# Will this change to a Trainium2 kernel pass its check?

The kernel runs 3 model parts in a row (falcon3, mt5d, qwen306) on the 8 cores of one Trainium2 chip. It is written with Tile and Bass and kept as a source tree under src/, which a build step joins into one file. The check builds it, runs it in the instruction-level simulator with the race detector on, and compares the outputs with a reference. The source before the change passes.

## The change

~~~diff
--- a/src/common/norm.py
+++ b/src/common/norm.py
@@ -13,15 +13,18 @@
         env.nc.tensor.matmul(out, lhsT=env.sb["ones"][:], rhs=part, start=i == 0, stop=i == len(parts) - 1)
 def apply_norm(env, out, xg, r, K, T):
     env.nc.vector.tensor_tensor(out, xg, r.unsqueeze(1).to_broadcast([128, K, T]), ALU.mult)
-def norm(env, out, x, gain, K, T, width, tmp, bank):
+def begin_norm(env, x, gain, K, T, tmp):
     nc = env.nc
     nc.scalar.activation(tmp["sq"], x, mybir.ActivationFunctionType.Square)
     nc.vector.tensor_tensor(tmp["xg"], x, gain.unsqueeze(2).to_broadcast([128, K, T]), ALU.mult)
-    yield 0, 0.3 + K * T / 1200
+def norm(env, out, K, T, width, tmp, bank):
     ps = env.ps.tile([128, T], F32, bank, "norm")
     column_sums(env, ps[:], [tmp["sq"][:, k, :] for k in range(K)])
     inv_rms(env, tmp["r"], ps[:], width)
-    yield cost(K, T), 0.65 + T / 600
-    apply_norm(env, out, tmp["xg"], tmp["r"], K, T)
-    yield 0, 0.25 + K * T / 900
+    yield cost(K, T), 0.6 + T / 600
+    cut = K // 2 if T > 64 else K
+    for lo, hi in ((0, cut), (cut, K)):
+        if lo < hi:
+            apply_norm(env, out[:, lo:hi, :], tmp["xg"][:, lo:hi, :], tmp["r"], hi - lo, T)
+    yield 0, 0.25 + cut * T / 900
 
--- a/src/common/softmax.py
+++ b/src/common/softmax.py
@@ -3,19 +3,23 @@
 ACT = mybir.ActivationFunctionType
 AX = mybir.AxisListType
 BIG = 3.0e38
-def softmax(env, probs, scores, stats, n):
-    env.nc.vector.tensor_reduce(stats[:, 0:1], scores, AX.X, ALU.max, negate=True)
+def softmax(env, parts, n):
+    for _, scores, stats in parts:
+        env.nc.vector.tensor_reduce(stats[:, 0:1], scores, AX.X, ALU.max, negate=True)
     yield 0, 0.2 + n / 900
-    yield from _finish(env, probs, scores, stats, 1.0, n)
-def masked_softmax(env, probs, scores, mask, negated, stats, n):
-    env.nc.vector.tensor_tensor_reduce(negated, scores, mask, -1.0, BIG, ALU.add, ALU.min, stats[:, 0:1])
+    yield from _finish(env, [(probs, scores, stats) for probs, scores, stats in parts], 1.0, n)
+def masked_softmax(env, parts, mask, n):
+    for _, scores, stats, negated in parts:
+        env.nc.vector.tensor_tensor_reduce(negated, scores, mask, -1.0, BIG, ALU.add, ALU.min, stats[:, 0:1])
     yield 0, 0.3 + n / 900
-    yield from _finish(env, probs, negated, stats, -1.0, n)
-def _finish(env, probs, scores, stats, sign, n):
+    yield from _finish(env, [(probs, negated, stats) for probs, _, stats, negated in parts], -1.0, n)
+def _finish(env, parts, sign, n):
     nc = env.nc
-    nc.scalar.activation(probs, scores, ACT.Exp, bias=stats[:, 0:1], scale=sign, accum_out=stats[:, 1:2])
-    yield 0, 0.35 + n / 1200
-    nc.vector.reciprocal(stats[:, 2:3], stats[:, 1:2])
-    nc.vector.tensor_scalar(probs, probs, stats[:, 2:3], None, ALU.mult)
-    yield 0, 0.4 + n / 1500
+    for probs, scores, stats in parts:
+        nc.scalar.activation(probs, scores, ACT.Exp, bias=stats[:, 0:1], scale=sign, accum_out=stats[:, 1:2])
+    yield 0, 0.3 + n / 1200
+    for probs, _, stats in parts:
+        nc.vector.reciprocal(stats[:, 2:3], stats[:, 1:2])
+        nc.vector.tensor_scalar(probs, probs, stats[:, 2:3], None, ALU.mult)
+        yield 0, 0.3 + n / 1500
 
--- a/src/falcon3/attention.py
+++ b/src/falcon3/attention.py
@@ -10,7 +10,7 @@
         nc.tensor.matmul(s[:], lhsT=sb["f_qk"][:, e, 0, rows], rhs=sb["f_qk"][:, e, 1, 0:keys], start=e == 0, stop=False)
     nc.tensor.matmul(s[:, rows], lhsT=sb["ident"][:], rhs=sb["f_mask"][:], start=False, stop=True)
     yield 0.5, 0.2
-    yield from softmax(env, sb[f"f_p{h}"][:], s[:], sb["f_stat"][:, 4 + 4 * h : 7 + 4 * h], keys)
+    yield from softmax(env, [(sb[f"f_p{h}"][:], s[:], sb["f_stat"][:, 4 + 4 * h : 7 + 4 * h])], keys)
     pt = env.ps.tile([128, h + 1, 128], BF16, 6, "pt")
     for k in range(h + 1):
         transpose(env, pt[:, k, :], sb[f"f_p{h}"][:, k * 128 : (k + 1) * 128])
--- a/src/falcon3/ffn.py
+++ b/src/falcon3/ffn.py
@@ -53,6 +53,7 @@
         if i >= 2:
             yield f"hid_{b.name}{i - 2}"
         yield from hidden(env, b, i, grain)
+    env.weaver.signal(f"hidden_{b.name}")
 def down_part(env, b, after_tiles=None):
     yield f"hid_{b.name}{c.HT // 2 - 1}"
     exchange.open(env, f"y0s_{b.name}", f"f_yall_{b.name}")
--- a/src/mt5d/attention.py
+++ b/src/mt5d/attention.py
@@ -1,15 +1,17 @@
 from concourse import mybir
 from src.common import exchange, gains
 from src.common.arena import BF16, F32
-from src.common.norm import norm
+from src.common.norm import begin_norm, norm
 from src.common.pe import cost, mm_group, transpose
 from src.common.softmax import masked_softmax, softmax
 from src.mt5d import config as c
 ALU = mybir.AluOpType
-def normed(env, b, x, gain, bank):
+def begin_normed(env, b, x, gain, lo, hi):
+    tmp = {name: env.sb[f"m_{name}_{b.name}"][:, lo:hi, :] for name in ("sq", "xg")}
+    begin_norm(env, x[:, lo:hi, :], gains.of(env, gain)[:, lo:hi], hi - lo, b.n, tmp)
+def normed(env, b, bank):
     tmp = {name: env.sb[f"m_{name}_{b.name}"][:] for name in ("sq", "xg", "r")}
-    out = env.sb[f"m_h_{b.name}"][:]
-    yield from norm(env, out, x, gains.of(env, gain), c.K, b.n, c.D, tmp, bank)
+    yield from norm(env, env.sb[f"m_h_{b.name}"][:], c.K, b.n, c.D, tmp, bank)
 def query_groups(env, b, w, out):
     own = env.ds(env.half_pe * b.w, b.w) if b.split else slice(0, b.n)
     for m, at in enumerate(c.TILES):
@@ -79,7 +81,7 @@
     env.weaver.signal(f"m{i}_{b.name}", 7.0)
     env.weaver.signal(f"sent:m{i}_{b.name}")
     yield cost(3 * n, b.w), 0
-def projected(env, b, i, w, x, out, banks):
+def projected(env, b, i, w, x, out, gain, banks):
     nc, sb = env.nc, env.sb
     yield f"m{i}_{b.name}"
     if not b.split:
@@ -95,27 +97,30 @@
             mm_group(nc, target, [(sb[f"{w}{m}"][:, g, cols], mix[:, g, m, 0:halves]) for m in range(2) for g in range(c.G)])
             yield cost(8, b.n), 0
         nc.vector.tensor_tensor(out[:, lo:hi, :], y[:], x[:, lo:hi, :], ALU.add)
-    yield 0, 0.3 + 0.002 * b.n
+        begin_normed(env, b, out, gain, lo, hi)
+    yield 0, 0.7 + 0.003 * b.n
 def self_attention(env, b, banks):
     sb, s_ = env.sb, b.name
     exchange.open(env, f"m0_{s_}", f"m_mixall0_{s_}")
     x0 = sb[b.x0][:]
-    yield from normed(env, b, x0, "mt5d_g_a", banks[0])
+    begin_normed(env, b, x0, "mt5d_g_a", 0, c.K)
+    yield 0, 0.3 + 0.006 * b.n
+    yield from normed(env, b, banks[0])
     yield "loaded:m_wv"
     yield project_self(env, b, banks), 0.4
     parts = scores(env, b, sb[f"m_k_{s_}"], b.n, banks[:2])
     yield cost(3, b.n), 0.1
     neg, stat, p, mask = (sb[f"{name}_{s_}"] for name in ("m_neg", "m_stat", "m_ps", "m_mask"))
     window = env.ds((1 - env.half_dve) * b.w, b.n) if b.split else slice(0, b.n)
-    for i, part in enumerate(parts):
-        yield from masked_softmax(env, p[:, i, 0 : b.n], part, mask[:, window], neg[:, i, :], stat[:, i, :], b.n)
+    work = [(p[:, i, 0 : b.n], part, stat[:, i, :], neg[:, i, :]) for i, part in enumerate(parts)]
+    yield from masked_softmax(env, work, mask[:, window], b.n)
     yield from mixed(env, b, 0, p, [sb[f"m_v_{s_}"][:, i, :] for i in range(len(b.tiles))], banks)
     yield "loaded:m_wo1"
-    yield from projected(env, b, 0, "m_wo", x0, sb[f"m_x1_{s_}"][:], banks)
+    yield from projected(env, b, 0, "m_wo", x0, sb[f"m_x1_{s_}"][:], "mt5d_g_c", banks)
 def cross_attention(env, b, banks):
     sb, s_ = env.sb, b.name
     exchange.open(env, f"m1_{s_}", f"m_mixall1_{s_}")
-    yield from normed(env, b, sb[f"m_x1_{s_}"][:], "mt5d_g_c", banks[0])
+    yield from normed(env, b, banks[0])
     yield "loaded:m_wcq"
     ps = env.ps.tile([128, 2, b.w], F32, banks[2], "q")
     query_groups(env, b, "m_wcq", ps)
@@ -125,9 +130,8 @@
     parts = scores(env, b, sb["m_kc"], c.S, banks[:2])
     yield 1.0 + 0.2 * b.slots, 0.1
     stat, p = sb[f"m_stat_{s_}"], sb[f"m_pc_{s_}"]
-    for i, part in enumerate(parts):
-        yield from softmax(env, p[:, i, :], part, stat[:, 3 + i, :], c.S)
+    yield from softmax(env, [(p[:, i, :], part, stat[:, 3 + i, :]) for i, part in enumerate(parts)], c.S)
     yield from mixed(env, b, 1, p, [sb["m_vc"][:, k, :] for k in range(c.SK)], banks)
     yield "loaded:m_wco1"
-    yield from projected(env, b, 1, "m_wco", sb[f"m_x1_{s_}"], sb[f"m_x2_{s_}"][:], banks)
+    yield from projected(env, b, 1, "m_wco", sb[f"m_x1_{s_}"], sb[f"m_x2_{s_}"][:], "mt5d_g_m", banks)
 
--- a/src/mt5d/ffn.py
+++ b/src/mt5d/ffn.py
@@ -9,7 +9,7 @@
 ALU = mybir.AluOpType
 def shares(env, b, banks):
     nc, sb, s = env.nc, env.sb, b.name
-    yield from normed(env, b, sb[f"m_x2_{s}"][:], "mt5d_g_m", banks[0])
+    yield from normed(env, b, banks[0])
     yield "loaded:m_wd"
     parts = []
     for i, w in enumerate(("m_wg", "m_wu")):
--- a/src/qwen306/attention.py
+++ b/src/qwen306/attention.py
@@ -1,7 +1,7 @@
 from concourse import mybir
 from src.common import gains
 from src.common.arena import BF16, F32
-from src.common.norm import inv_rms, norm
+from src.common.norm import begin_norm, inv_rms, norm
 from src.common.pe import cost, mm_group, transpose
 from src.common.softmax import softmax
 from src.qwen306 import config as c
@@ -9,7 +9,9 @@
 ACT = mybir.ActivationFunctionType
 def normed(env, x, gain, bank):
     tmp = {name: env.sb["q_" + name][:] for name in ("sq", "xg", "r")}
-    yield from norm(env, env.sb["q_h"][:], x, gains.of(env, gain), c.K, c.B, c.D, tmp, bank)
+    begin_norm(env, x, gains.of(env, gain), c.K, c.B, tmp)
+    yield 0, 0.4
+    yield from norm(env, env.sb["q_h"][:], c.K, c.B, c.D, tmp, bank)
 def project(env, bank):
     nc, sb = env.nc, env.sb
     yield "loaded:q_wv"
@@ -47,7 +49,7 @@
     nc.tensor.matmul(new, lhsT=sb["q_qf"][:].rearrange("p c n -> p (c n)"), rhs=sb["q_kx"][:], start=True, stop=False)
     nc.tensor.matmul(new, lhsT=sb["q_maskT"][:], rhs=sb["ident"][0 : c.B, 0 : c.B], start=False, stop=True)
     yield 2.4, 0.2
-    yield from softmax(env, sb["q_p"][:], s[:, 0 : c.COLS], sb["q_stat"][:], c.COLS)
+    yield from softmax(env, [(sb["q_p"][:], s[:, 0 : c.COLS], sb["q_stat"][:])], c.COLS)
     yield "loaded:q_v3"
     pt = env.ps.tile([128, 5, 128], BF16, bank, "pt")
     for k in range(5):
--- a/src/schedule.py
+++ b/src/schedule.py
@@ -19,7 +19,7 @@
     cache.prepare(env)
 def first_block(env):
     exchange.open(env, "s0", "m_firstall")
-    yield from ffn.hidden_part(env, f.BLOCKS[0])
+    yield "hidden_a"
     yield from ffn.down_part(env, f.BLOCKS[0], after_tiles=m_tasks.send_first)
 def keys(env):
     yield "loaded:q_kn0"
@@ -34,12 +34,13 @@
     env.weaver.run([
         ("front", f_tasks.front(env, early)),
         ("project0", f_tasks.project(env, 0)),
-        ("ffn_a", first_block(env)),
+        ("hidden_a", ffn.hidden_part(env, a)),
         ("project1", f_tasks.project(env, 1)),
+        ("hidden_b", ffn.hidden_part(env, b, grain=8)),
+        ("down_a", first_block(env)),
         ("short", m_tasks.short(env, (6, 7, 6))),
         ("qwen306", q_tasks.chain(env, 6)),
         ("memory", memory.task(env, 2)),
-        ("hidden_b", ffn.hidden_part(env, b, grain=8)),
         ("keys", keys(env)),
         ("reduce_a", output.reduce(env, a)),
         ("down_b", ffn.down_part(env, b)),
~~~

## Review

The diff moves hidden_part into its own task, adds a signal named hidden_a or hidden_b, and makes first_block wait for hidden_a. From the hunks of src/schedule.py and src/falcon3/ffn.py: which lines of src/ signal or wait on these names, and which lines define signal, run and the weaver that must order tasks with the same names?

~~~text
$ grep -rnE 'hidden_|first_block|down_part|def signal|def run|class Weaver|weaver\.|hid_' src
src/schedule.py:20:def first_block(env):
src/schedule.py:22:    yield from ffn.hidden_part(env, f.BLOCKS[0])
src/schedule.py:23:    yield from ffn.down_part(env, f.BLOCKS[0], after_tiles=m_tasks.send_first)
src/schedule.py:34:    env.weaver.run([
src/schedule.py:37:        ("ffn_a", first_block(env)),
src/schedule.py:42:        ("hidden_b", ffn.hidden_part(env, b, grain=8)),
src/schedule.py:45:        ("down_b", ffn.down_part(env, b)),
src/schedule.py:51:def run(tc, ins, outs):
src/qwen306/cache.py:35:    env.weaver.signal("keys")
src/qwen306/blocks.py:17:    env.weaver.signal(f"q{i}", 5.5)
src/common/stream.py:33:        self.free_at = max(self.free_at, env.weaver.now) + env.sizes[name] * 128 / RATE + pause
src/common/stream.py:34:        env.weaver.events[f"loaded:{name}"] = self.free_at + LATENCY
src/common/weave.py:1:class Weaver:
src/common/weave.py:4:    def signal(self, name, delay=0.0):
src/common/weave.py:20:    def run(self, tasks):
src/common/env.py:27:        return self.weaver.log, self.exchanges.taken
src/mt5d/plan.py:39:            Buf(f"m_hid_{s}", [128, 2, n], BF16),
src/mt5d/memory.py:27:    env.weaver.signal("memory")
src/mt5d/attention.py:79:    env.weaver.signal(f"m{i}_{b.name}", 7.0)
src/mt5d/attention.py:80:    env.weaver.signal(f"sent:m{i}_{b.name}")
src/mt5d/ffn.py:23:    yield from gelu_gate(env, sb[f"m_hid_{s}"][:], parts[0], parts[1], t, z, 2 * b.n)
src/mt5d/ffn.py:24:    hid, out = sb[f"m_hid_{s}"], sb[f"m_y_{s}"][:].rearrange("p r (k t) -> p k r t", k=c.K)
src/mt5d/ffn.py:41:    env.weaver.signal(f"m2_{s}", 6.0)
src/mt5d/ffn.py:47:    env.weaver.signal(f"m3_{s}", 6.0)
src/mt5d/tasks.py:23:    env.weaver.signal("s0", 9.0)
src/mt5d/tasks.py:42:    env.weaver.signal("m2_s", 6.0)
src/falcon3/output.py:17:    env.weaver.signal(f"y0g_{b.name}", 5.5)
src/falcon3/plan.py:47:            Buf(f"f_hid_{b.name}", [128, c.HT, b.n], BF16),
src/falcon3/attention.py:26:    env.weaver.signal(f"mix{h}", 7.5)
src/falcon3/ffn.py:33:    env.weaver.spawn(gate(env, b, i, ps))
src/falcon3/ffn.py:36:    yield from silu_gate(env, env.sb[f"f_hid_{b.name}"][:, 2 * i : 2 * i + 2, :], ps[:, 0:2, :], ps[:, 2:4, :], t, 2 * b.n)
src/falcon3/ffn.py:37:    env.weaver.signal(f"hid_{b.name}{i}")
src/falcon3/ffn.py:40:    hid = sb[f"f_hid_{b.name}"]
src/falcon3/ffn.py:48:def hidden_part(env, b, grain=16):
src/falcon3/ffn.py:54:            yield f"hid_{b.name}{i - 2}"
src/falcon3/ffn.py:56:def down_part(env, b, after_tiles=None):
src/falcon3/ffn.py:57:    yield f"hid_{b.name}{c.HT // 2 - 1}"
src/falcon3/ffn.py:66:    env.weaver.signal(f"y0s_{b.name}", 9.0)
src/falcon3/qkv.py:23:            env.weaver.signal(f"values{h}", 0.5)
src/falcon3/oproj.py:24:    env.weaver.signal(f"x1{h}", 9.0 + 4 * h)
(42 lines in all)
~~~

The result showed src/common/weave.py:1-20 defining Weaver, signal and run, and src/falcon3/ffn.py:33-57 spawning gates and waiting on hid names; two lines were cut off. Coming from those definitions: how does Weaver choose the next task, what happens when every task waits on an unsignalled name, and can a task share a name with an event?

~~~text
$ cat -n src/common/weave.py | sed -n '1,60p'
1	class Weaver:
2	    def __init__(self, env):
3	        self.env, self.now, self.step, self.events, self.log, self.taken = env, 0.0, 0, {}, [], set()
4	    def signal(self, name, delay=0.0):
5	        assert name not in self.events, name
6	        self.events[name] = None
7	        self._raised.append((name, delay))
8	    def unlock(self, name):
9	        self.taken.remove(name)
10	    def spawn(self, generator):
11	        self._spawned.append(generator)
12	    def ready_at(self, task):
13	        at = task["at"]
14	        if task["need"] is not None and task["need"].startswith("lock:"):
15	            at = float("inf") if task["need"][5:] in self.taken else at
16	        elif task["need"] is not None:
17	            when = self.events.get(task["need"])
18	            at = float("inf") if when is None else max(at, when)
19	        return at
20	    def run(self, tasks):
21	        live = [dict(name=name, gen=gen, at=0.0, need=None) for name, gen in tasks]
22	        while live:
23	            ready = [t for t in live if self.ready_at(t) <= self.now]
24	            if not ready:
25	                at = min(self.ready_at(t) for t in live)
26	                assert at < float("inf"), f"tasks wait for ever: {[(t['name'], t['need']) for t in live]}"
27	                self.now = at
28	                continue
29	            task = ready[0]
30	            if task["need"] is not None and task["need"].startswith("lock:"):
31	                self.taken.add(task["need"][5:])
32	            task["need"], self._raised, self._spawned = None, [], []
33	            self.step += 1
34	            self.env.begin(self.step)
35	            begun = self.now
36	            said = next(task["gen"], None)
37	            done = said is None
38	            said = said or (0.0, 0.0)
39	            if isinstance(said, str):
40	                task["need"] = said
41	            else:
42	                self.now += said[0]
43	                task["at"] = self.now + said[1]
44	            place = next((i for i, t in enumerate(live) if t is task), 0)
45	            for generator in self._spawned:
46	                live.insert(place, dict(name=task["name"] + "+", gen=generator, at=self.now, need=None))
47	            for name, delay in self._raised:
48	                self.events[name] = self.now + delay
49	            if done:
50	                live.remove(task)
51	            self.log.append((round(begun, 2), task["name"], said))
52	        return self.now
~~~

Weaver runs the first ready task in list order, moves its clock on when no task is ready yet, asserts if no live task has a finite time, and keeps event names apart from task names; env.begin receives each step number. The import of BF16 and F32 from src.common.arena in the diff points to the memory: how does the arena place buffers and decide when their bytes are free?

~~~text
$ cat -n src/common/arena.py | sed -n '1,70p'
1	from concourse import mybir
2	SBUF_BYTES = 207 * 1024
3	BANK = 2048
4	F32, BF16 = mybir.dt.float32, mybir.dt.bfloat16
5	WIDTH = {F32: 4, BF16: 2}
6	class Buf:
7	    def __init__(self, name, shape, dtype):
8	        self.name, self.shape, self.dtype = name, list(shape), dtype
9	        size = WIDTH[dtype]
10	        for n in shape[1:]:
11	            size *= n
12	        self.bytes = -(-size // 32) * 32
13	        self.offset = self.first = self.last = self.since = self.until = self.margin = None
14	def solve(bufs, slack=0.0):
15	    placed = []
16	    def apart(a, b):
17	        first, then = (a, b) if a.last < b.first else (b, a)
18	        margin = first.margin if first.margin > 5 else first.margin * slack
19	        return first.last < then.first and first.until + margin <= then.since
20	    for b in sorted(bufs, key=lambda b: (-b.bytes, b.first)):
21	        at = 0
22	        for o in sorted((o for o in placed if not apart(o, b)), key=lambda o: o.offset):
23	            if at + b.bytes <= o.offset:
24	                break
25	            at = max(at, o.offset + o.bytes)
26	        b.offset = at
27	        placed.append(b)
28	    return max(b.offset + b.bytes for b in placed)
29	def place(bufs, spans, clock, lent, loaded):
30	    used = [b for b in bufs if b.name in spans]
31	    for b in used:
32	        b.first, b.last = spans[b.name]
33	        b.since, b.until = clock[b.first], clock[b.last]
34	        b.margin = 12.0 if b.name in lent else 3.0
35	        if b.name in loaded:
36	            b.margin = 0.0
37	    for slack in (1.5, 1.0, 0.6, 0.3, 0.0):
38	        if solve(used, slack) <= SBUF_BYTES:
39	            return {b.name: b for b in used}
40	    raise AssertionError(f"SBUF plan needs {solve(used)} of {SBUF_BYTES} bytes")
41	class Arena:
42	    def __init__(self, pool, plan):
43	        self.pool, self.plan, self.tiles = pool, plan, {}
44	    def __getitem__(self, name):
45	        if name not in self.tiles:
46	            b = self.plan[name]
47	            self.tiles[name] = self.pool.tile(b.shape, b.dtype, name=name, offset=b.offset)
48	        return self.tiles[name]
49	class Banks:
50	    def __init__(self, pool):
51	        self.pool, self.count = pool, 0
52	    def tile(self, shape, dtype, bank, name="ps"):
53	        self.count += 1
54	        return self.pool.tile(list(shape), dtype, name=f"{name}_{self.count}", offset=bank * BANK)
~~~

The grep printed src/mt5d/plan.py:39 with m_hid, one of the mt5d buffers that sit beside m_sq, m_xg and m_r named in the attention hunk. Where are m_sq, m_xg, m_x1, m_h, m_neg and m_stat declared?

~~~text
$ cat -n src/mt5d/plan.py | sed -n '1,60p'
1	from src.common.arena import BF16, F32, Buf
2	from src.mt5d import config as c
3	def bufs():
4	    out = [
5	        Buf("m_mem0", [128, 3, c.D], BF16),
6	        Buf("m_mem1", [128, 2, c.D], BF16),
7	        Buf("m_memT", [128, c.K, c.S], BF16),
8	        Buf("m_kc", [128, 2, c.S], BF16),
9	        Buf("m_vc", [128, c.SK, c.HW], BF16),
10	        Buf("m_first", [128, 96], BF16),
11	        Buf("m_firstall", [128, 8, 96], BF16),
12	        Buf("m_x0_s", [128, c.K, 16], BF16),
13	        Buf("m_x0_w", [128, c.K, 192], BF16),
14	        Buf("m_wd", [128, 2, c.D], BF16),
15	    ]
16	    out += [Buf(name, [128, c.G, c.D], BF16) for name in ("m_wo0", "m_wo1", "m_wco0", "m_wco1")]
17	    out += [Buf(name, [128, c.K, c.HW], BF16) for name in ("m_wck", "m_wcv", "m_wq", "m_wk", "m_wv", "m_wcq")]
18	    out += [Buf(name, [128, c.K, c.OWN_FFN], BF16) for name in ("m_wg", "m_wu")]
19	    for b in c.BLOCKS.values():
20	        n, w, s, rows = b.n, b.w, b.name, b.width
21	        out += [
22	            Buf(f"m_mask_{s}", [rows, n + (w if b.split else 0)], BF16),
23	            Buf(f"m_h_{s}", [128, c.K, n], BF16),
24	            Buf(f"m_sq_{s}", [128, c.K, n], BF16),
25	            Buf(f"m_xg_{s}", [128, c.K, n], F32),
26	            Buf(f"m_r_{s}", [128, n], F32),
27	            Buf(f"m_x1_{s}", [128, c.K, n], F32),
28	            Buf(f"m_x2_{s}", [128, c.K, n], F32),
29	            Buf(f"m_q_{s}", [128, 2, 128], BF16),
30	            Buf(f"m_k_{s}", [128, 2, n], BF16),
31	            Buf(f"m_v_{s}", [128, len(b.tiles), c.HW], BF16),
32	            Buf(f"m_neg_{s}", [rows, b.slots, n], F32),
33	            Buf(f"m_stat_{s}", [rows, 6, 3], F32),
34	            Buf(f"m_ps_{s}", [rows, b.slots, b.pad], BF16),
35	            Buf(f"m_pc_{s}", [rows, b.slots, c.S], BF16),
36	            Buf(f"m_pt_{s}", [128, b.slots * c.SK, b.width], BF16),
37	            Buf(f"m_t_{s}", [128, 2, n], F32),
38	            Buf(f"m_z_{s}", [128, 2, n], F32),
39	            Buf(f"m_hid_{s}", [128, 2, n], BF16),
40	            Buf(f"m_y_{s}", [128, 8, c.K * b.part], BF16),
41	            Buf(f"m_yall_{s}", [128, 8, c.K * (b.part if b.split else 16)], BF16),
42	            Buf(f"m_y1_{s}", [128, c.K * b.part], BF16),
43	            Buf(f"m_y1all_{s}", [128, 8, c.K * b.part], BF16),
44	            Buf(f"m_y1t_{s}", [128, c.K, 8, b.part], BF16),
45	            Buf(f"m_y1n_{s}", [96, 2, c.D], BF16),
46	        ]
47	        for i in range(2):
48	            out += [Buf(f"m_mix{i}_{s}", [128, 2, w], BF16), Buf(f"m_mixall{i}_{s}", [128, 8, 2 * w], BF16)]
49	    return out
50	def loads(env):
51	    add, ins = env.stream.add, env.ins
52	    def tiles(name):
53	        return ins["mt5d_" + name].rearrange("(k p) n -> p k n", p=128)
54	    def rows(name, source):
55	        v = ins["mt5d_" + source].rearrange("(g q) n -> q g n", g=c.G)
56	        for i, at in enumerate(c.TILES):
57	            add(f"{name}{i}", v[at : at + 128], "mt5d")
58	    for buf, name in (("m_wq", "w_q"), ("m_wk", "w_k"), ("m_wv", "w_v")):
59	        add(buf, tiles(name), "mt5d")
60	    rows("m_wo", "w_o")
~~~

arena.py places each buffer by the first and last recorded step plus time margins, so a longer lifetime can move other offsets; plan.py gives m_sq, m_xg, m_x1 separate Buf entries. From the hunk of src/falcon3/ffn.py: which PSUM banks, tiles and locks do hidden, gate, hidden_part and down_part use?

~~~text
$ cat -n src/falcon3/ffn.py | sed -n '1,80p'
1	from concourse import mybir
2	from src.common import exchange
3	from src.common.arena import F32
4	from src.common.gate import silu_gate
5	from src.common.norm import column_sums, inv_rms
6	from src.common.pe import cost, mm_group
7	from src.falcon3 import config as c
8	from src.falcon3.plan import gate_up
9	ALU = mybir.AluOpType
10	def normed(env, h):
11	    nc, sb = env.nc, env.sb
12	    x, r = sb[f"f_xall{h}"], sb[f"f_r{h}"]
13	    ps = env.ps.tile([128, c.H], F32, 2, "r")
14	    column_sums(env, ps[:], [x[:, core, 2 * c.H : 3 * c.H] for core in range(8)])
15	    inv_rms(env, r[:], ps[:], c.D)
16	    yield cost(8, c.H), 0.9
17	    for k in range(0, c.KT, 2):
18	        src = x[:, k // 2, 0 : 2 * c.H].rearrange("p (m t) -> p m t", m=2)
19	        row = r[:].unsqueeze(1).to_broadcast([128, 2, c.H])
20	        (nc.gpsimd if k % 6 == 4 else nc.vector).tensor_tensor(sb[f"f_h{h}"][:, k : k + 2, :], src, row, ALU.mult)
21	        yield 0, 0.4
22	def hidden(env, b, i, grain):
23	    nc, sb = env.nc, env.sb
24	    x = sb[f"f_h{b.half}"]
25	    ps = env.ps.tile([128, 4, b.n], F32, b.banks[i % 2], "gu")
26	    for j in range(4):
27	        w, m = ("f_wg", "f_wu")[j // 2], (2 * i + j % 2) % 4
28	        cols = slice(m * 128, (m + 1) * 128)
29	        for k in range(c.KT):
30	            nc.tensor.matmul(ps[:, j, :], lhsT=gate_up(env, w, i // 2, k)[:, cols], rhs=x[:, k, :], start=k == 0, stop=k == c.KT - 1)
31	            if (k + 1) % grain == 0:
32	                yield cost(grain, b.n), 0
33	    env.weaver.spawn(gate(env, b, i, ps))
34	def gate(env, b, i, ps):
35	    t = env.sb[f"f_t_{b.name}"][:, i % 2]
36	    yield from silu_gate(env, env.sb[f"f_hid_{b.name}"][:, 2 * i : 2 * i + 2, :], ps[:, 0:2, :], ps[:, 2:4, :], t, 2 * b.n)
37	    env.weaver.signal(f"hid_{b.name}{i}")
38	def down(env, b, i):
39	    nc, sb = env.nc, env.sb
40	    hid = sb[f"f_hid_{b.name}"]
41	    y = sb[f"f_y_{b.name}"][:].rearrange("p r (m t) -> p (r m) t", m=2)
42	    ps = env.ps.tile([128, 4, b.n], F32, b.banks[i % 2], "down")
43	    for j in range(4):
44	        mm_group(nc, ps[:, j, :], [(sb[f"f_wd{i}"][:, k, j * 128 : j * 128 + 128], hid[:, k, :]) for k in range(c.HT)])
45	        if j == 3:
46	            (nc.vector.tensor_copy if i % 2 else nc.scalar.copy)(y[:, 4 * i : 4 * i + 4, :], ps[:])
47	        yield cost(c.HT, b.n), 0
48	def hidden_part(env, b, grain=16):
49	    yield f"x1{b.half}"
50	    yield from normed(env, b.half)
51	    for i in range(c.HT // 2):
52	        yield f"loaded:f_wu{i // 2}1"
53	        if i >= 2:
54	            yield f"hid_{b.name}{i - 2}"
55	        yield from hidden(env, b, i, grain)
56	def down_part(env, b, after_tiles=None):
57	    yield f"hid_{b.name}{c.HT // 2 - 1}"
58	    exchange.open(env, f"y0s_{b.name}", f"f_yall_{b.name}")
59	    for i in range(4):
60	        yield f"loaded:f_wd{i}"
61	        yield from down(env, b, i)
62	        if after_tiles and i == 1:
63	            yield 0, 0.3
64	            after_tiles(env)
65	    exchange.spread(env, f"y0s_{b.name}", env.sb[f"f_y_{b.name}"][:].rearrange("p r f -> p (r f)"))
66	    env.weaver.signal(f"y0s_{b.name}", 9.0)
~~~

The order also depends on the task list, which src/schedule.py:34-50 in the first grep pointed to. What is the full task list?

~~~text
$ cat -n src/schedule.py | sed -n '1,80p'
1	from src.common import consts, env as environment, exchange, gains
2	from src.falcon3 import config as f
3	from src.falcon3 import ffn, output
4	from src.falcon3 import plan as f_plan
5	from src.falcon3 import tasks as f_tasks
6	from src.mt5d import config as m
7	from src.mt5d import memory, prepare
8	from src.mt5d import plan as m_plan
9	from src.mt5d import tasks as m_tasks
10	from src.qwen306 import cache
11	from src.qwen306 import plan as q_plan
12	from src.qwen306 import tasks as q_tasks
13	DECLARED = ("f_mixall0", "f_mixall1", "f_xall0", "f_xall1")
14	def all_bufs():
15	    return consts.bufs() + gains.bufs() + f_plan.bufs() + m_plan.bufs() + q_plan.bufs()
16	def early(env):
17	    for b in m.BLOCKS.values():
18	        prepare.mask(env, b)
19	    cache.prepare(env)
20	def first_block(env):
21	    exchange.open(env, "s0", "m_firstall")
22	    yield from ffn.hidden_part(env, f.BLOCKS[0])
23	    yield from ffn.down_part(env, f.BLOCKS[0], after_tiles=m_tasks.send_first)
24	def keys(env):
25	    yield "loaded:q_kn0"
26	    cache.rope_matrix(env)
27	    yield from cache.keys(env, 2)
28	def play(env):
29	    m_plan.window_loads(env)
30	    f_plan.loads(env)
31	    m_plan.loads(env)
32	    q_plan.loads(env)
33	    a, b = f.BLOCKS
34	    env.weaver.run([
35	        ("front", f_tasks.front(env, early)),
36	        ("project0", f_tasks.project(env, 0)),
37	        ("ffn_a", first_block(env)),
38	        ("project1", f_tasks.project(env, 1)),
39	        ("short", m_tasks.short(env, (6, 7, 6))),
40	        ("qwen306", q_tasks.chain(env, 6)),
41	        ("memory", memory.task(env, 2)),
42	        ("hidden_b", ffn.hidden_part(env, b, grain=8)),
43	        ("keys", keys(env)),
44	        ("reduce_a", output.reduce(env, a)),
45	        ("down_b", ffn.down_part(env, b)),
46	        ("reduce_b", output.reduce(env, b)),
47	        ("whole", m_tasks.block(env, m.BLOCKS["w"], (0, 3, 2))),
48	        ("store_a", output.store(env, a)),
49	        ("store_b", output.store(env, b)),
50	    ])
51	def run(tc, ins, outs):
52	    with tc.manual_schedule():
53	        environment.perform(tc, ins, outs, all_bufs(), DECLARED, play)
~~~

Hazards named: (a) PSUM banks, since ffn.py:13 takes bank 2 for hidden_b's norm and now outranks memory, which schedule.py:41 gives bank 2; (b) hidden_b and down_a sharing b.banks; (c) SBUF lifetimes; (d) split reads of xg and scores. From ps.tile and the need "lock:" in weave.py: which banks, tiles and locks exist across src/?

~~~text
$ grep -rnE 'ps\.tile\(|lock:|unlock\(|banks=|Block\(|BLOCKS =|namedtuple|HT =|HT,|\bbanks?\b.*\(0|release' src
src/qwen306/attention.py:16:    ps = env.ps.tile([128, 512], F32, bank, "qkv")
src/qwen306/attention.py:23:    sums = env.ps.tile([128, 48], F32, bank + 1, "sums")
src/qwen306/attention.py:30:    turned = env.ps.tile([128, 48], F32, bank, "turned")
src/qwen306/attention.py:42:    s = env.ps.tile([128, 1024], F32, bank, "s")
src/qwen306/attention.py:52:    pt = env.ps.tile([128, 5, 128], BF16, bank, "pt")
src/qwen306/attention.py:60:    mix = env.ps.tile([128, 4, 16, 2], F32, bank + 1, "mix")
src/qwen306/cache.py:28:        ps = env.ps.tile([128, 2, c.ST, 128], BF16, bank, "kT")
src/qwen306/blocks.py:12:    y = env.ps.tile([128, c.K, c.B], F32, bank, "y")
src/qwen306/blocks.py:27:    gu = env.ps.tile([128, 6, c.B], F32, bank + 1, "gu")
src/qwen306/blocks.py:39:    ps = env.ps.tile([c.B, c.K, 128], BF16, bank, "out")
src/common/norm.py:21:    ps = env.ps.tile([128, T], F32, bank, "norm")
src/common/gains.py:21:    ps = env.ps.tile([128, TOTAL], BF16, bank, "gains")
src/common/weave.py:8:    def unlock(self, name):
src/common/weave.py:14:        if task["need"] is not None and task["need"].startswith("lock:"):
src/common/weave.py:30:            if task["need"] is not None and task["need"].startswith("lock:"):
src/common/exchange.py:14:            signal = self.cc.remote_sem_update_broadcast(word, release=[out])
src/common/exchange.py:32:    ps = env.ps.tile([rows, cols], F32, bank, name)
src/common/pe.py:11:    ps = env.ps.tile([128, 512], F32, bank, "warm")
src/mt5d/config.py:10:class Block:
src/mt5d/config.py:20:BLOCKS = {
src/mt5d/config.py:21:    "s": Block("s", 16, 16, ((0, 0, 64), (0, 64, 32), (0, 96, 32)), "m_x0_s"),
src/mt5d/config.py:22:    "w": Block("w", 192, 96, ((0, 0, 96), (1, 0, 96), (2, 0, 96)), "m_x0_w"),
src/mt5d/memory.py:8:        ps = env.ps.tile([128, c.K, 128], BF16, bank, "memT")
src/mt5d/memory.py:17:            ps = env.ps.tile([128, 320], F32, bank, "kc")
src/mt5d/memory.py:23:        ps = env.ps.tile([128, c.HW], F32, bank, "vc")
src/mt5d/attention.py:22:    q = env.ps.tile([128, 2, b.w], F32, banks[0], "q")
src/mt5d/attention.py:24:    k = env.ps.tile([128, 2, b.n], F32, banks[1], "k")
src/mt5d/attention.py:29:    pv = env.ps.tile([128, 2, c.HW], F32, banks[2], "v")
src/mt5d/attention.py:37:        tile = env.ps.tile([128, n], F32, banks[0], "s")
src/mt5d/attention.py:40:        views[0] = env.ps.tile([b.w, n], F32, banks[0], "s")
src/mt5d/attention.py:41:        views[1] = env.ps.tile([b.w, 2 * n], F32, banks[1], "s")
src/mt5d/attention.py:55:        pt = env.ps.tile([128, n, 128], BF16, banks[slot % 2], "pt")
src/mt5d/attention.py:64:    mix = env.ps.tile([128, 3, 128], F32, banks[2], "mix")
src/mt5d/attention.py:91:        y = env.ps.tile([128, hi - lo, b.n], F32, banks[j], "o")
src/mt5d/attention.py:120:    ps = env.ps.tile([128, 2, b.w], F32, banks[2], "q")
src/mt5d/ffn.py:16:        part = env.ps.tile([128, 2, b.n], F32, banks[i], "gu")
src/mt5d/ffn.py:26:        y = env.ps.tile([128, hi - lo, b.n], F32, banks[i], "y")
src/mt5d/ffn.py:55:        nat = env.ps.tile([96, c.K, 128], BF16, banks[half], "nat")
src/falcon3/config.py:6:HT = OWN_FFN // 128
src/falcon3/config.py:11:class Block:
(58 lines in all)
~~~

The printed grep lines, cut at 40 of 58, show several families of PSUM tiles and no task that yields a lock; the Block values of falcon3 were not shown. src/falcon3/config.py:11 defines that Block class. Which banks do blocks a and b hold for hidden and down, and how many columns and halves do they cover?

~~~text
$ cat -n src/falcon3/config.py | sed -n '1,40p'
1	T, D, HEAD, FFN = 256, 2048, 256, 8192
2	H = 128
3	OWN = D // 8
4	OWN_FFN = FFN // 8
5	KT = D // 128
6	HT = OWN_FFN // 128
7	CHUNK = 512
8	ROOT_SCALE = 0.25
9	FIRST = 16
10	SEND = (2 * H + H + 2 * FIRST, 2 * H + H)
11	class Block:
12	    def __init__(self, name, half, banks):
13	        self.name, self.half, self.banks, self.t0, self.n = name, half, banks, half * H, H
14	BLOCKS = (Block("a", 0, (3, 4)), Block("b", 1, (0, 1)))
~~~

Block a holds banks 3 and 4 and block b holds 0 and 1, each tile of 4 x 128 F32 filling one 2048-byte bank, so hidden_b and down_a do not share. The norm on bank 2 (ffn.py:13) remains, beside memory with bank 2 (schedule.py:41). Does src/mt5d/memory.py leave a yield between the matmuls of one bank-2 tile?

~~~text
$ cat -n src/mt5d/memory.py | sed -n '1,30p'
1	from src.common.arena import BF16, F32
2	from src.common.pe import cost, mm_group, transpose
3	from src.mt5d import config as c
4	def task(env, bank):
5	    nc, sb = env.nc, env.sb
6	    for s in range(c.SK):
7	        yield f"loaded:m_mem{s // 3}"
8	        ps = env.ps.tile([128, c.K, 128], BF16, bank, "memT")
9	        for k in range(c.K):
10	            transpose(env, ps[:, k, :], sb[f"m_mem{s // 3}"][:, s % 3, k * 128 : (k + 1) * 128])
11	        out = sb["m_memT"][:, :, s * 128 : (s + 1) * 128]
12	        (nc.scalar.copy if s % 2 else nc.vector.tensor_copy)(out, ps[:])
13	        yield 6 * 0.06, 0.9
14	    yield "loaded:m_wck"
15	    for m, at in enumerate(c.TILES):
16	        for lo, hi in ((0, 320), (320, 640)):
17	            ps = env.ps.tile([128, 320], F32, bank, "kc")
18	            mm_group(nc, ps[:], [(sb["m_wck"][:, k, at : at + 128], sb["m_memT"][:, k, lo:hi]) for k in range(c.K)])
19	            (nc.scalar.copy if m else nc.vector.tensor_copy)(sb["m_kc"][:, m, lo:hi], ps[:])
20	            yield cost(6, 320), 0.7
21	    yield "loaded:m_wcv"
22	    for s in range(c.SK):
23	        ps = env.ps.tile([128, c.HW], F32, bank, "vc")
24	        mm_group(nc, ps[:], [(sb["m_memT"][:, k, s * 128 : (s + 1) * 128], sb["m_wcv"][:, k, :]) for k in range(c.K)])
25	        (nc.vector.tensor_copy if s % 2 else nc.scalar.copy)(sb["m_vc"][:, s, :], ps[:])
26	        yield cost(6, c.HW), 0.5
27	    env.weaver.signal("memory")
~~~

Memory allocates, fills and copies each bank-2 tile without a yield inside (lines 8-13, 17-20, 23-26), so the hidden_b norm cannot cut into one. Still open: schedule.py:47 gives the task whole banks 0, 3 and 2, which down_a and hidden_b also use. What does src/mt5d/tasks.py, named by m_tasks.block, make whole and short wait for?

~~~text
$ cat -n src/mt5d/tasks.py | sed -n '1,60p'
1	from concourse import mybir
2	from src.common import exchange
3	from src.common.exchange import sum8
4	from src.mt5d import attention, ffn, prepare
5	from src.mt5d import config as c
6	ALU = mybir.AluOpType
7	def block(env, b, banks):
8	    prepare.zeros(env, b)
9	    for i, n in enumerate((128, 64)):
10	        yield f"y0g_{'ab'[i]}"
11	        x0 = env.sb[f"f_y0all_{'ab'[i]}"][:, 0:3, :].rearrange("p r (m t) -> p (r m) t", m=2)[:, :, 0:n]
12	        env.nc.gpsimd.tensor_copy(env.sb[b.x0][:, :, i * 128 : i * 128 + n], x0)
13	        yield 0, 1.0
14	    yield from attention.self_attention(env, b, banks)
15	    yield from attention.cross_attention(env, b, banks)
16	    exchange.open(env, f"m2_{b.name}", f"m_yall_{b.name}")
17	    yield from ffn.shares(env, b, banks)
18	    yield from ffn.output(env, b, banks)
19	def send_first(env):
20	    y = env.sb["f_y_a"][:].rearrange("p r (m t) -> p (r m) t", m=2)
21	    env.nc.vector.tensor_copy(env.sb["m_first"][:].rearrange("p (k t) -> p k t", k=c.K), y[:, 0 : c.K, 0:16])
22	    exchange.gather(env, "s0", env.sb["m_first"][:])
23	    env.weaver.signal("s0", 9.0)
24	def burst(env, i, arrived):
25	    env.stream.wait_for(arrived)
26	    env.stream.open(f"burst{i}")
27	def short(env, banks):
28	    nc, sb, b = env.nc, env.sb, c.BLOCKS["s"]
29	    prepare.zeros(env, b)
30	    yield "s0"
31	    burst(env, 0, "m_firstall")
32	    total = sum8(env, sb["m_firstall"], 128, 96, banks[0], "x0")
33	    first = sb["f_xall0"][:, 0:3, 384:416].rearrange("p r (m t) -> p r m t", m=2)
34	    x0 = sb["m_x0_s"][:].rearrange("p (r m) t -> p r m t", m=2)
35	    nc.vector.tensor_tensor(x0, total[:].rearrange("p (r m t) -> p r m t", r=3, m=2), first, ALU.add)
36	    yield 0.4, 0.3
37	    yield from attention.self_attention(env, b, banks)
38	    yield from attention.cross_attention(env, b, banks)
39	    exchange.open(env, "m2_s", "m_yall_s")
40	    yield from ffn.shares(env, b, banks)
41	    exchange.gather(env, "m2_s", sb["m_y_s"][:].rearrange("p r k -> p (r k)"))
42	    env.weaver.signal("m2_s", 6.0)
~~~

whole waits for y0g_a and y0g_b (lines 9-10); whether down_b precedes both signals was not shown. short waits for s0. Still open: SBUF lifetimes once hidden_b runs earlier and m_sq and m_xg are also written in projected. From env.begin in weave.py:34 and perform in schedule.py:53: does src/common/env.py record spans by tile lookup or by use, and do both passes share one order?

~~~text
$ cat -n src/common/env.py | sed -n '1,80p'
1	from concourse import bass
2	from src.common.arena import Arena, Banks, place
3	from src.common.exchange import GROUPS, Exchanges
4	from src.common.rehearsal import Blank, Recorder
5	from src.common.stream import Stream
6	from src.common.weave import Weaver
7	class Env:
8	    def __init__(self, tc, ins, outs, sb, ps, sizes):
9	        self.tc, self.nc, self.ins, self.outs, self.sb, self.ps, self.sizes = tc, tc.nc, ins, outs, sb, ps, sizes
10	        self.weaver = Weaver(self)
11	        self.stream = Stream(self)
12	    def begin(self, step):
13	        self.sb.step = step
14	    def lend(self, src):
15	        if isinstance(src, Blank):
16	            self.sb.lent.add(src.buffer)
17	    def ds(self, start, n):
18	        return start if isinstance(start, Blank) else bass.ds(start, n)
19	    def ranks(self):
20	        self.half_dve = self.nc.vector.partition_id() % 2
21	        self.pid_pool = self.nc.gpsimd.partition_id()
22	    def rank_pe(self):
23	        self.half_pe = self.nc.tensor.partition_id() % 2
24	    def play(self, cc, declared, play):
25	        self.exchanges = Exchanges(self, cc, declared)
26	        play(self)
27	        return self.weaver.log, self.exchanges.taken
28	def perform(tc, ins, outs, bufs, declared, play):
29	    recorder = Recorder(bufs)
30	    env = Env(Blank(), Blank(), Blank(), recorder, Blank(), recorder.sizes)
31	    for name in declared:
32	        recorder[name]
33	    log, sems = env.play(Blank(), declared, play)
34	    clock = [0.0] + [at for at, _, _ in log]
35	    plan = place(bufs, recorder.spans, clock, recorder.lent, env.stream.loaded)
36	    with tc.tile_pool(name="arena", bufs=1) as sbuf, tc.psum_pool(name="banks", bufs=1) as psum:
37	        env = Env(tc, ins, outs, Arena(sbuf, plan), Banks(psum), {name: b.bytes for name, b in plan.items()})
38	        free = [env.sb[name][:] for name in declared]
39	        with tc.collective(replica_groups=GROUPS, shared_outs=free, sems=sems) as cc:
40	            assert env.play(cc, declared, play) == (log, sems), "the schedule differs from its rehearsal"
~~~

env.py shows Arena placement from recorder.spans and an assert that both passes agree (lines 34-40), but not whether spans follow lookups or uses; that lies in the imported rehearsal. Also open: short and qwen306 both hold banks 6 and 7 while s0 may come later. Which task waits fix that order, which lines update spans, and which touch semaphores?

~~~text
$ grep -rnE 'yield f?"[a-km-z]|spans|\.buffer|self\.used|sems|self\.taken\[|taken\.append' src
src/qwen306/blocks.py:19:    yield f"q{i}"
src/qwen306/tasks.py:14:    yield "m2_s"
src/qwen306/tasks.py:21:    yield "keys"
src/common/arena.py:29:def place(bufs, spans, clock, lent, loaded):
src/common/arena.py:30:    used = [b for b in bufs if b.name in spans]
src/common/arena.py:32:        b.first, b.last = spans[b.name]
src/common/rehearsal.py:6:            self.recorder.note(self.buffer)
src/common/rehearsal.py:33:        self.step, self.spans, self.lent, self.loaded = 0, {}, set(), set()
src/common/rehearsal.py:35:        self.spans.setdefault(name, [self.step, self.step])[1] = self.step
src/common/env.py:16:            self.sb.lent.add(src.buffer)
src/common/env.py:33:    log, sems = env.play(Blank(), declared, play)
src/common/env.py:35:    plan = place(bufs, recorder.spans, clock, recorder.lent, env.stream.loaded)
src/common/env.py:39:        with tc.collective(replica_groups=GROUPS, shared_outs=free, sems=sems) as cc:
src/common/env.py:40:            assert env.play(cc, declared, play) == (log, sems), "the schedule differs from its rehearsal"
src/common/exchange.py:8:        return self.cc.sems[self.taken - 1]
src/mt5d/attention.py:84:    yield f"m{i}_{b.name}"
src/mt5d/attention.py:124:    yield "memory"
src/mt5d/ffn.py:43:    yield f"m2_{s}"
src/mt5d/ffn.py:49:    yield f"m3_{s}"
src/mt5d/tasks.py:10:        yield f"y0g_{'ab'[i]}"
src/mt5d/tasks.py:30:    yield "s0"
src/falcon3/output.py:9:    yield f"y0s_{b.name}"
src/falcon3/output.py:10:    yield f"sent:m{b.half}_s"
src/falcon3/output.py:21:    yield f"y0g_{b.name}"
src/falcon3/attention.py:19:    yield f"values{h}"
src/falcon3/ffn.py:49:    yield f"x1{b.half}"
src/falcon3/ffn.py:54:            yield f"hid_{b.name}{i - 2}"
src/falcon3/ffn.py:57:    yield f"hid_{b.name}{c.HT // 2 - 1}"
src/falcon3/tasks.py:58:    yield f"mix{h}"
src/falcon3/tasks.py:60:        yield "attended"
~~~

The waits show qwen306 at m2_s (qwen306/tasks.py:14), which short signals at tasks.py:42, and reduce_b at y0s_b (falcon3/output.py:9), which down_b signals. Spans are updated at rehearsal.py:35, and rehearsal.py:6 notes self.buffer on a trigger that was not shown, and exchange.py:8 returns cc.sems by count. The SBUF total stays open. Does the changed kernel pass the check?

## Verdict

1. Change: hidden_a and hidden_b are tasks ahead of down_a; Square and the gain product of mt5d's cross-attention and FFN norms move into projected; softmax is batched by stage. 2. Order: down_part still waits for the last hid signal (ffn.py:57), hidden_part for the one two back (ffn.py:54). Signal hidden_a follows hidden_part, and weave.py:29 picks by list order, so no new cycle is seen. 3. PSUM: block a holds banks 3, 4 and block b 0, 1 (config.py:14). The hidden_b norm takes bank 2, but memory fills and copies each bank-2 tile inside one step (memory.py:8-26). whole waits for y0g_a and y0g_b (mt5d/tasks.py:10); y0g_b comes from output.py, after the y0s_b wait there. qwen306 waits for m2_s, which short signals last, so banks 6 and 7 likely keep their order. 4. SBUF: m_sq and m_xg keep their first use in self_attention and their last in the norm of shares, f_hid_b likely starts earlier; arena.py:29-40 re-plans from rehearsed spans. f_wg and f_wu likely end sooner. The total was not computed and the trigger of rehearsal.py:6 was not read, so this is open and weighs most; likely it fits. 5. Values: each lo:hi slice of xg and sq comes from the matching out slice; batched parts use separate stat and neg slots. 6. Semaphores: the diff adds no exchange; exchange.py:8 picks by count. The full file was not read, so this is only likely closed.

Forecast: passes.

## The check

~~~text
tile_stack_falcon3_mt5d_qwen306.py: 37 modules, 1575 lines
Relative error of output 0 in the simulator: 4.362e-03
Relative error of output 1 in the simulator: 7.114e-03
Relative error of output 2 in the simulator: 7.183e-03
1 passed
~~~

## What the pass rests on

The changed kernel passed with errors of at most 7.183e-03. hidden_b now stands ahead of down_a, and its start still rests on the wait for x1 at falcon3/ffn.py:49, printed earlier. What does src/common/exchange.py do for declared buffers such as f_xall1?

~~~text
$ cat -n src/common/exchange.py | sed -n '1,50p'
1	from src.common.arena import F32
2	GROUPS = [list(range(8))]
3	class Exchanges:
4	    def __init__(self, env, cc, declared):
5	        self.env, self.cc, self.declared, self.taken, self.live = env, cc, declared, 0, {}
6	    def sem(self):
7	        self.taken += 1
8	        return self.cc.sems[self.taken - 1]
9	    def open(self, name, dst):
10	        out, word = self.env.sb[dst][:], None
11	        if dst not in self.declared:
12	            word = self.sem()
13	            self.cc.shared_outs = (*self.cc.shared_outs, out)
14	            signal = self.cc.remote_sem_update_broadcast(word, release=[out])
15	            self.cc.last_word = signal.ins.remote_sem_inc()
16	        self.live[name] = (dst, word, self.sem())
17	    def send(self, name, src, how, pattern):
18	        dst, word, data = self.live.pop(name)
19	        self.env.lend(src)
20	        cc, out = self.cc, self.env.sb[dst][:]
21	        if word is not None:
22	            cc.wait_inc(word, cc.last_word, block_collective=True)
23	        inc = cc.remote_dma_broadcast_einops(out, src, remote_sem=data, **{how: pattern})
24	        cc.wait_inc(data, inc, acquire=[out])
25	def open(env, name, dst):
26	    env.exchanges.open(name, dst)
27	def gather(env, name, src):
28	    env.exchanges.send(name, src, "repeat", "R p f -> S p R f")
29	def spread(env, name, src):
30	    env.exchanges.send(name, src, "rearrange", "R p (S f) -> S p R f")
31	def sum8(env, recv, rows, cols, bank, name="sum"):
32	    ps = env.ps.tile([rows, cols], F32, bank, name)
33	    for r in range(8):
34	        env.nc.tensor.matmul(ps[:], lhsT=env.sb["ident"][0:rows, 0:rows], rhs=recv[:, r, :], start=r == 0, stop=r == 7)
35	    return ps
~~~

This needs the sending side too: the first grep pointed to src/falcon3/oproj.py:24, which signals x1 with a delay of 9 plus 4 per half. Where does that file gather into f_xall, and which engine or step writes the data that the wait at ffn.py:49 stands for?

~~~text
$ cat -n src/falcon3/oproj.py | sed -n '1,30p'
1	from concourse import mybir
2	from src.common import exchange, gains
3	from src.common.arena import F32
4	from src.common.pe import cost, mm_group
5	from src.falcon3 import config as c
6	ALU = mybir.AluOpType
7	ACT = mybir.ActivationFunctionType
8	def project(env, h):
9	    nc, sb = env.nc, env.sb
10	    y = [env.ps.tile([128, c.H], F32, 2 * m + h, "o") for m in range(2)]
11	    mix = sb[f"f_mixall{h}"][:].rearrange("p r (e t) -> p r e t", e=2)
12	    x1, sq, send = sb[f"f_res{h}"], sb[f"f_sq{h}"], sb[f"f_send{h}"]
13	    gain = gains.of(env, "falcon3_g_m")
14	    for m in range(2):
15	        cols = slice(m * 128, (m + 1) * 128)
16	        mm_group(nc, y[m][:], [(sb["f_wo"][:, r, e, cols], mix[:, r, e, :]) for r in range(8) for e in range(2)])
17	        nc.vector.tensor_tensor(x1[:, m, :], y[m][:], sb["f_xown"][:, m, h * c.H : (h + 1) * c.H], ALU.add)
18	        nc.scalar.activation(sq[:, m, :], x1[:, m, :], ACT.Square)
19	        nc.vector.tensor_scalar(send[:, m * c.H : (m + 1) * c.H], x1[:, m, :], gain[:, m : m + 1], None, ALU.mult)
20	    nc.vector.tensor_tensor(send[:, 2 * c.H : 3 * c.H], sq[:, 0, :], sq[:, 1, :], ALU.add)
21	    if h == 0:
22	        nc.gpsimd.tensor_copy(send[:, 3 * c.H :].rearrange("p (m t) -> p m t", m=2), x1[:, :, 0 : c.FIRST])
23	    exchange.gather(env, f"x1{h}", send[:])
24	    env.weaver.signal(f"x1{h}", 9.0 + 4 * h)
25	    yield cost(32, c.H), 1.0
~~~

exchange.py gives declared buffers no ready word (lines 11-15); send holds later uses of the receiver through acquire (line 24), and oproj.py:23-24 sends before signalling x1. A read of f_xall issued before that send would also come before the wait of line 24 in the program. Does lib/concourse refuse a read of an unwritten or shared tile at the build, or leave it to the simulator?

~~~text
$ grep -rnE 'uninitialized|potentially conflicting|never written|not written|unwritten|shared_outs|before it (is|was) written' lib/concourse
(library or docs, not printed)
~~~

timeline_sim.py:176 is a switch, on by default, for a simulator check of uninitialized reads; that line shows no refusal at the build, so it is only likely that the build accepts such a read. Before the x1 wait is taken from hidden_b's norm, src/falcon3/tasks.py, imported as f_tasks in schedule.py:5, must be read: does front keep its accumulators across a yield, and when does project wait?

~~~text
$ cat -n src/falcon3/tasks.py | sed -n '1,75p'
1	from src.common import consts, exchange, gains
2	from src.common.pe import warm
3	from src.falcon3 import attention, oproj, plan, prep, qkv
4	def front(env, extra):
5	    nc, sb = env.nc, env.sb
6	    nc.vector.memset(sb["warm"][:], 0.0)
7	    plan.load_x(env)
8	    env.stream.open("x")
9	    plan.load_small(env)
10	    nc.scalar.preload_act_table_set("natural_log_exp_and_others")
11	    consts.build(env)
12	    warm(env, 9, 5)
13	    env.ranks()
14	    plan.load_own(env)
15	    env.stream.open("window")
16	    consts.causal(nc, sb["f_mask"][:], 128)
17	    gains.load(env)
18	    extra(env)
19	    nc.vector.tensor_copy(sb["f_ga32"][:], sb["f_ga"][:])
20	    acc = qkv.accumulators(env)
21	    prep.transposed(env, 0)
22	    prep.squares(env, 2)
23	    prep.transposed(env, 1)
24	    prep.squares(env, 0)
25	    prep.squares(env, 1)
26	    qkv.project(env, acc, 0)
27	    prep.transposed(env, 2)
28	    prep.squares(env, 3)
29	    prep.stats(env)
30	    cs = prep.angles(env)
31	    qkv.project(env, acc, 1)
32	    prep.transposed(env, 3)
33	    qkv.project(env, acc, 2)
34	    prep.tables(env, cs)
35	    qkv.project(env, acc, 3)
36	    for h in range(2):
37	        exchange.open(env, f"mix{h}", f"f_mixall{h}")
38	        exchange.open(env, f"x1{h}", f"f_xall{h}")
39	    yield 18.0, 0
40	    qkv.rope(env, acc, 0)
41	    env.weaver.spawn(beside(env, acc))
42	    yield 0, 2.3
43	    yield from attention.attend(env, 0)
44	    qkv.rope(env, acc, 1)
45	    yield 0, 2.3
46	    yield from attention.attend(env, 1)
47	    env.weaver.signal("attended")
48	def beside(env, acc):
49	    yield from qkv.values(env, acc, 0)
50	    env.rank_pe()
51	    yield 1.3, 0
52	    yield from qkv.values(env, acc, 1)
53	    prep.own(env)
54	    yield 0.3, 0.4
55	    gains.build(env, 7)
56	    yield 0.1, 0
57	def project(env, h):
58	    yield f"mix{h}"
59	    if h == 1:
60	        yield "attended"
61	    yield from oproj.project(env, h)
62	    if h == 0:
63	        env.stream.wait_for("f_xall0")
64	        env.stream.open("ffn")
65	        env.stream.open("mt5d")
66	    else:
67	        warm(env, 8, 5)
68	        yield 2.0, 0
~~~

front keeps its qkv accumulators from acc across yields up to the rope call of line 44 and signals attended after attend(env, 1) (tasks.py:20, 44, 46-47), and project 1 waits for mix1 and attended before its send (lines 58-61). A norm of hidden_b that waits for attended alone should likely stand before that send. What does the check report when the x1 wait follows that norm?

The change puts hidden_b ahead of down_a, so its norm may come as soon as its wait allows. The wait for x11 at ffn.py:49 guards that: oproj.py:23-24 gathers into f_xall1 before raising the signal, and exchange.py:24 makes later accesses wait for the arrival. With attended instead, the norm's column sums should likely be issued before that gather and read f_xall1 unwritten on the Tensor engine. The x1 wait after the norm keeps the hidden tiles in their old place.

~~~diff
--- a/src/falcon3/ffn.py
+++ b/src/falcon3/ffn.py
@@ -46,8 +46,9 @@
             (nc.vector.tensor_copy if i % 2 else nc.scalar.copy)(y[:, 4 * i : 4 * i + 4, :], ps[:])
         yield cost(c.HT, b.n), 0
 def hidden_part(env, b, grain=16):
+    yield "attended" if b.half else "x10"
+    yield from normed(env, b.half)
     yield f"x1{b.half}"
-    yield from normed(env, b.half)
     for i in range(c.HT // 2):
         yield f"loaded:f_wu{i // 2}1"
         if i >= 2:
~~~

The kernel should likely build, and the simulator should likely stop in the norm's matmul at column_sums in src/common/norm.py with an uninitialized read of f_xall1, before any output is compared.

~~~text
tile_stack_falcon3_mt5d_qwen306.py: 37 modules, 1576 lines
E   concourse.bass_interp.WorkerFailure: Worker process crashed during simulation: 1 (exit code 1), 2 (exit code 1), 3 (exit code 1), 4 (exit code 1), 5 (exit code 1), 6 (exit code 1), 7 (exit code 1), 8 (exit code 1)
E   Worker 1 raised RuntimeError: Attempt to read data for sbuf tensor f_xall1_105 (id: 9) accessed memory that's uninitialized [len(self.mem_ids) = 219]
E   caused by RuntimeError: in instruction I-698: OpDebugInfo(OpDebugInfoData { op_name: None, tensorizer_id: None, filename: Some("tile_stack_falcon3_mt5d_qwen306.py"), lineno: Some(423), bass_funcname: Some("common_norm__column_sums"), kernel_name: Some("test_tile_stack_falcon3_mt5d_qwen306:timed_kernel"), 
E   (The other workers' errors are in this exception's `raised`, and on stderr.)
1 failed
~~~

## Why

In the changed src/schedule.py, hidden_b stands ahead of down_a, yet src/falcon3/ffn.py:49 still holds its norm until the weaver event x11. src/falcon3/oproj.py:23-24 gathers into f_xall1 before raising that event, so the norm's reads follow the gather in the program. The changed kernel passed, with errors of at most 7.183e-03. With hidden_b's norm waiting for attended instead, and for x11 only after it, the kernel built, and worker 1 stopped in common_norm__column_sums on an uninitialized read of f_xall1. These runs bear out this one wait; they do not isolate the PSUM banks, the SBUF plan, the batched softmax or the sliced norm. In these runs, hidden_b's norm held where it waited for the event raised after the gather into f_xall1, and failed where it waited for attended alone.

Read before the verdict: src/common/weave.py:1-60, src/common/arena.py:1-70, src/mt5d/plan.py:1-60, src/falcon3/ffn.py:1-80, src/schedule.py:1-80, src/falcon3/config.py:1-40, src/mt5d/memory.py:1-30, src/mt5d/tasks.py:1-60, src/common/env.py:1-80.
